# Will this change to a Trainium2 kernel pass its check?

The kernel runs 3 model parts in a row (aimv2, helium, llama1b) on the 8 cores of one Trainium2 chip. It is written with Tile and Bass and kept as a source tree under src/, which a build step joins into one file. The check builds it, runs it in the instruction-level simulator with the race detector on, and compares the outputs with a reference. The source before the change passes.

## The change

~~~diff
--- a/src/aimv2/stages.py
+++ b/src/aimv2/stages.py
@@ -2,9 +2,10 @@
 from src.aimv2 import config, front, loads
 from src.aimv2 import mlp as hidden
 from src.aimv2 import output as projection
-from src.common import norms
-from src.helium import fold
+from src.common import norms, pe
+from src.helium import angles, fold
 from src.helium import loads as h_loads
+from src.llama1b import loads as l_loads
 def attention(K):
     with K.section("aimv2_attention") as (nc, A, L, W, R):
         loads.first(nc, A, W, K.ins, K.table)
@@ -14,8 +15,12 @@
         loads.third(nc, A, W, K.ins)
         h_loads.small(nc, A, W, K.ins)
         front.run(nc, A, L, W, R)
+        angles.twice(nc, A, L, W)
     K.X.move(K.A["a_mixS"][:, :, :], K.A["a_mixT"][:, :], rearrange="R e (S t) -> S e R t", sizes=dict(R=8, S=8, t=64))
 def output(K):
+    with K.section("aimv2_wait") as (nc, A, L, W, R):
+        pe.warm(nc, A, L, 8)
+        angles.turn(nc, A, L, R)
     with K.section("aimv2_output") as (nc, A, L, W, R):
         n = projection.residual(nc, A, L, W, R)
         for g in range(2):
@@ -23,47 +28,63 @@
             if g == 0:
                 L.pe.hold(nc.sync, L.pe.n)
                 loads.fourth(nc, A, W, K.ins)
-                h_loads.raw(nc, A, W, K.ins, "q")
+                for name in ("q", "k", "v"):
+                    h_loads.raw(nc, A, W, K.ins, name)
+        pe.warm(nc, A, L, 2)
         n = projection.factor(nc, A, L, R, A["a_sq"], A["a_rs"][:, :], s, 1024, config.EPS)
         for h in range(2):
             projection.spread(nc, A, L, h, n)
-        fold.gains(nc, A, L, W)
         nc.scalar.preload_act_table_set("silu_and_others")
-        L.ends(A, pe="a_wo a_mixS a_sq ones consts", act="a_xrT a_x1 a_sq a_rs eps", dve="a_xrT a_x1 a_xg a_g a_rs h_g2 h_g")
+        L.ends(A, pe="a_wo a_mixS a_sq ones consts", act="a_xrT a_x1 a_sq a_rs eps", dve="a_xrT a_x1 a_xg a_g a_rs")
     for h in range(2):
         K.X.move(K.A[f"a_hmT{h}"][:, :, :, :], K.A[f"a_hm{h}"][:, :, :], repeat="R p k t -> S p R k t")
-def mlp(K, h, p):
-    with K.section(f"aimv2_mlp{h}{p}") as (nc, A, L, W, R):
-        n = 0
-        if p == 0:
-            for m in range(3):
-                n = hidden.up(nc, A, L, R, h, m)
-                if m == 0:
-                    L.pe.hold(nc.sync, L.pe.n)
-                    if h == 0:
-                        h_loads.raw(nc, A, W, K.ins, "k")
-                        h_loads.raw(nc, A, W, K.ins, "v")
-                        fold.chunks(nc, A, L, W, "q", range(8))
-                    else:
-                        h_loads.output(nc, A, W, K.ins)
-            L.ends(A, pe=f"a_wg a_wu a_hmT{h}", act=f"a_sil{h}", dve=f"a_sil{h}")
-            if h == 1:
-                nc.scalar.preload_act_table_set(norms.TABLES)
-        hidden.down(nc, A, L, R, h, p, n)
-        if p == 0 and h == 1:
-            fold.chunks(nc, A, L, W, "k", range(8))
-        if p == 1 and h == 1:
-            fold.chunks(nc, A, L, W, "v", range(8))
-        L.ends(A, pe=f"a_wd a_hid{h}", dve=f"a_hid{h}")
+    with K.section("helium_fold_q") as (nc, A, L, W, R):
+        fold.gains(nc, A, L, W)
+        fold.chunks(nc, A, L, W, "q", range(8))
+        L.ends(A, dve="h_g2 h_g")
+        pe.warm(nc, A, L, 10)
+def send(K, h, p):
     K.X.move(K.A[f"a_rp{h}{p}"][:, :, :, :], K.A[f"a_yp{h}{p}"][:, :, :, :].rearrange("p s k t -> p (s k t)"),
              rearrange="R p (S k t) -> S p R k t", sizes=dict(R=8, S=8, k=4, t=32))
-def close(K, h):
-    with K.section(f"aimv2_close{h}") as (nc, A, L, W, R):
+def down(K, h, p, fill=None):
+    with K.section(f"aimv2_down{h}{p}") as (nc, A, L, W, R):
+        hidden.down(nc, A, L, R, h, p, 0)
+        L.ends(A, pe=f"a_wd a_hid{h}")
+    send(K, h, p)
+def first_up(K):
+    with K.section("aimv2_up0") as (nc, A, L, W, R):
+        for m in range(3):
+            hidden.up(nc, A, L, R, 0, m)
+            if m == 1:
+                L.pe.hold(nc.sync, L.pe.n)
+                h_loads.output(nc, A, W, K.ins)
+                l_loads.small(nc, A, W, K.ins)
+                l_loads.cache(nc, A, W, K.ins, "K")
+                l_loads.weights(nc, A, W, K.ins)
+                l_loads.cache(nc, A, W, K.ins, "V")
+            if m < 2:
+                fold.chunks(nc, A, L, W, "k", range(4 * m, 4 * m + 4))
+        L.ends(A, pe="a_wg a_wu a_hmT0", act="a_sil0", dve="a_sil0 a_hid0")
+def second_up(K):
+    with K.section("aimv2_up1") as (nc, A, L, W, R):
+        for m in range(2):
+            hidden.up(nc, A, L, R, 1, m)
+            fold.chunks(nc, A, L, W, "v", range(4 * m, 4 * m + 4))
         for p in range(2):
-            s = closing.reduce(nc, A, L, R, h, p)
-        closing.norm(nc, A, L, R, h, s)
-        L.ends(A, pe=f"a_rp{h}0 a_rp{h}1 a_sq{h} ones consts", act=f"a_y{h} a_sq{h} a_rs{h} eps", dve=f"a_y{h} a_rs{h} a_x1")
-    K.X.move(K.A[f"a_uT{h}"][:, :, :, :], K.A[f"a_u{h}"][:, :, :], repeat="R p k t -> S p R k t")
+            s = closing.reduce(nc, A, L, R, 0, p)
+        hidden.up(nc, A, L, R, 1, 2)
+        nc.scalar.preload_act_table_set(norms.TABLES)
+        closing.norm(nc, A, L, R, 0, s)
+        L.ends(A, pe="a_wg a_wu a_hmT1 a_rp00 a_rp01 a_sq0 ones consts", act="a_sil1 a_y0 a_sq0 a_rs0 eps",
+               dve="a_sil1 a_hid1 a_y0 a_rs0 a_x1")
+    K.X.move(K.A["a_uT0"][:, :, :, :], K.A["a_u0"][:, :, :], repeat="R p k t -> S p R k t")
+def close(K):
+    with K.section("aimv2_close") as (nc, A, L, W, R):
+        for p in range(2):
+            s = closing.reduce(nc, A, L, R, 1, p)
+        closing.norm(nc, A, L, R, 1, s)
+        L.ends(A, pe="a_rp10 a_rp11 a_sq1 ones consts", act="a_y1 a_sq1 a_rs1 eps", dve="a_y1 a_rs1 a_x1")
+    K.X.move(K.A["a_uT1"][:, :, :, :], K.A["a_u1"][:, :, :], repeat="R p k t -> S p R k t")
 def rows(K, h):
     with K.section(f"aimv2_rows{h}") as (nc, A, L, W, R):
         closing.rows(nc, A, L, R, h)
--- a/src/helium/stages.py
+++ b/src/helium/stages.py
@@ -1,10 +1,7 @@
 from concourse import bass
-from src.helium import angles, attend as attention, output as projection, qkv, rope
-def prepare(K):
-    with K.section("helium_twice") as (nc, A, L, W, R):
-        angles.twice(nc, A, L, W)
-    with K.section("helium_angles") as (nc, A, L, W, R):
-        angles.turn(nc, A, L, R)
+from src.helium import attend as attention
+from src.helium import output as projection
+from src.helium import qkv, rope
 def part(K, p):
     with K.section(f"helium_qkv{p}") as (nc, A, L, W, R):
         a = qkv.pair(nc, A, L, R, p, 0, "act")
@@ -12,26 +9,23 @@
         rope.turn(nc, A, L, R, p, (a, d))
         qkv.values(nc, A, L, R, p, d)
         L.ends(A, pe=f"a_uT{p} h_fq h_fk h_fv h_qb consts", act="h_qb h_v", dve="h_qb h_t2 h_qr h_csT")
-def attend(K, i):
-    with K.section(f"helium_attend{i}") as (nc, A, L, W, R):
-        banks = attention.scores(nc, A, L, R, i, 0)
-        n = attention.weights(nc, A, L, R, i, banks)
-        n = attention.turn(nc, A, L, R, i, n)
-        attention.mix(nc, A, L, R, i, n, i == 0)
-        L.ends(A, pe=f"h_qr h_p{i} h_v h_pT{i} consts", act=f"h_p{i} h_stat{i} h_pT{i}", dve=f"h_p{i} h_stat{i} h_pT{i}")
+def weights(K, i):
+    with K.section(f"helium_weights{i}") as (nc, A, L, W, R):
+        attention.weights(nc, A, L, R, i, attention.scores(nc, A, L, R, i, 0))
+        L.ends(A, pe="h_qr consts", act=f"h_p{i} h_stat{i}", dve=f"h_p{i} h_stat{i}")
+def mix(K, i):
+    with K.section(f"helium_mix{i}") as (nc, A, L, W, R):
+        attention.mix(nc, A, L, R, i, attention.turn(nc, A, L, R, i, 0), i == 0)
+        L.ends(A, pe=f"h_p{i} h_v h_pT{i} consts", act=f"h_pT{i}", dve=f"h_pT{i}")
     if i == 0:
         K.X.move(K.A["h_scoutA"][:, :, :, :], K.A["h_scout"][:, :, :], repeat="R p h t -> S p R h t")
     K.X.move(K.A[f"h_mixA{i}"][:, :, :, :], K.A[f"h_mix{i}"][:, :, :], repeat="R p h t -> S p R h t")
-def first(K):
-    part(K, 0)
-    attend(K, 0)
-def second(K):
-    part(K, 1)
-def scout(K):
+def residual(K, blocks):
     with K.section("helium_residual") as (nc, A, L, W, R):
         column = bass.ds((nc.vector.partition_id() % 4) * 256, 256)
-        for i in range(3):
+        for i in blocks:
             projection.residual(nc, A, L, column, i)
+def scout(K):
     with K.section("helium_scout") as (nc, A, L, W, R):
         projection.scout(nc, A, L, R)
     K.X.move(K.A["h_x3A"][:, :, :, :], K.A["h_x3"][:, :, :], repeat="R p n t -> S p R n t")
--- a/src/llama1b/stages.py
+++ b/src/llama1b/stages.py
@@ -1,33 +1,38 @@
-from src.llama1b import cache, loads, mix, output as projection, project as projections, rope, scores
-def prepare(K):
-    with K.section("llama1b_loads") as (nc, A, L, W, R):
-        loads.small(nc, A, W, K.ins)
-        for which in ("K", "V"):
-            loads.cache(nc, A, W, K.ins, which)
-        loads.weights(nc, A, W, K.ins)
-        loads.output(nc, A, W, K.ins)
+from src.llama1b import cache, loads, mix as mixing
+from src.llama1b import output as projection
+from src.llama1b import project as projections
+from src.llama1b import rope, scores as scoring
+def constants(K):
+    with K.section("llama1b_constants") as (nc, A, L, W, R):
         cache.constants(nc, A, L)
-        cache.angles(nc, A, L, W)
+def keys(K):
+    with K.section("llama1b_keys") as (nc, A, L, W, R):
         n = [cache.pairs(nc, A, L, W, "K", c) for c in range(2)]
         for a in range(8):
             cache.turn(nc, A, L, R, a, "dve" if a % 2 else "act", n[a // 4])
+def values(K):
+    with K.section("llama1b_values") as (nc, A, L, W, R):
         for c in range(2):
             cache.pairs(nc, A, L, W, "V", c)
 def merge(K):
     with K.section("llama1b_merge") as (nc, A, L, W, R):
         for which in ("k", "v"):
             loads.side(nc, A, W, K.ins, which)
+        loads.output(nc, A, W, K.ins)
+        cache.angles(nc, A, L, W)
         for which in ("k", "v"):
             cache.merge(nc, A, L, W, which)
 def project(K):
     with K.section("llama1b_project") as (nc, A, L, W, R):
         n = rope.turn(nc, A, L, R, *projections.run(nc, A, L, R))
         rope.place(nc, A, L, R, n)
-def attend(K):
-    with K.section("llama1b_attend") as (nc, A, L, W, R):
-        new, old, n = scores.run(nc, A, L, R, 0)
-        n, d = scores.weights(nc, A, L, R, new, old, n)
-        mix.run(nc, A, L, R, mix.turn(nc, A, L, R, n), d)
+def weights(K):
+    with K.section("llama1b_weights") as (nc, A, L, W, R):
+        new, old, n = scoring.run(nc, A, L, R, 0)
+        scoring.weights(nc, A, L, R, new, old, n)
+def mix(K):
+    with K.section("llama1b_mix") as (nc, A, L, W, R):
+        mixing.run(nc, A, L, R, mixing.turn(nc, A, L, R, 0), 0)
 def output(K):
     with K.section("llama1b_output") as (nc, A, L, W, R):
         projection.parts(nc, A, L, R, 0)
--- a/src/schedule.py
+++ b/src/schedule.py
@@ -1,35 +1,47 @@
 from src.aimv2 import config as a_config
-from src.aimv2 import stages as a_stages
+from src.aimv2 import stages as aimv2
 from src.common import consts, kit
 from src.helium import config as h_config
-from src.helium import stages as h_stages
+from src.helium import stages as helium
 from src.llama1b import config as l_config
-from src.llama1b import stages as l_stages
+from src.llama1b import stages as llama
 def run(tc, ins, outs):
     K = kit.Kit(tc, ins, (consts.TENSORS, a_config.TENSORS, h_config.TENSORS, l_config.TENSORS))
     with K.exchanges():
-        a_stages.attention(K)
-        a_stages.output(K)
-        for h in range(2):
-            a_stages.mlp(K, h, 0)
-            a_stages.mlp(K, h, 1)
-        h_stages.prepare(K)
-        l_stages.prepare(K)
-        for h in range(2):
-            a_stages.close(K, h)
-            a_stages.rows(K, h)
-        h_stages.first(K)
-        h_stages.second(K)
-        h_stages.scout(K)
-        l_stages.merge(K)
-        h_stages.attend(K, 1)
-        h_stages.attend(K, 2)
-        l_stages.project(K)
-        l_stages.attend(K)
-        for i in range(3):
-            h_stages.output(K, i)
-        l_stages.output(K)
-        l_stages.total(K)
+        aimv2.attention(K)
+        llama.constants(K)
+        aimv2.output(K)
+        aimv2.first_up(K)
+        aimv2.down(K, 0, 0)
+        aimv2.down(K, 0, 1)
+        aimv2.second_up(K)
+        aimv2.down(K, 1, 0)
+        aimv2.down(K, 1, 1)
+        aimv2.rows(K, 0)
+        helium.part(K, 0)
+        aimv2.close(K)
+        helium.weights(K, 0)
+        helium.mix(K, 0)
+        aimv2.rows(K, 1)
+        llama.keys(K)
+        helium.residual(K, (0,))
+        helium.scout(K)
+        llama.merge(K)
+        helium.part(K, 1)
+        llama.project(K)
+        helium.weights(K, 1)
+        helium.weights(K, 2)
+        llama.weights(K)
+        helium.mix(K, 1)
+        helium.mix(K, 2)
+        helium.residual(K, (1, 2))
+        llama.values(K)
+        helium.output(K, 0)
+        llama.mix(K)
+        llama.output(K)
+        helium.output(K, 1)
+        helium.output(K, 2)
+        llama.total(K)
         nc = K.nc
         nc.sync.dma_start(out=outs[0][:, :].rearrange("(i p) n -> p i n", p=128), in_=K.A["a_y0A"][:, :, :])
         for i in range(3):
~~~

## Review

The change reorders sections across three models and splits Helium and Llama attention into separate sections. Which files does src hold, so that the memory placement, semaphores and section code can be found?

~~~text
$ wc -l src/*
    1 src/NAME
   35 src/aimv2/attend.py
   36 src/aimv2/close.py
   26 src/aimv2/config.py
   45 src/aimv2/front.py
   30 src/aimv2/loads.py
   42 src/aimv2/mlp.py
   35 src/aimv2/norm.py
   51 src/aimv2/output.py
   30 src/aimv2/qkv.py
   71 src/aimv2/stages.py
  206 src/build.py
   35 src/common/arena.py
   31 src/common/consts.py
    3 src/common/dtypes.py
    7 src/common/evac.py
   14 src/common/exchange.py
   26 src/common/kit.py
   34 src/common/lanes.py
   12 src/common/layout.py
   20 src/common/norms.py
   17 src/common/pe.py
   15 src/common/ring.py
   14 src/common/softmax.py
   23 src/common/stream.py
   16 src/helium/angles.py
   58 src/helium/attend.py
   17 src/helium/config.py
   21 src/helium/fold.py
   13 src/helium/loads.py
   27 src/helium/output.py
   29 src/helium/qkv.py
   25 src/helium/rope.py
   41 src/helium/stages.py
   34 src/llama1b/cache.py
   14 src/llama1b/config.py
   19 src/llama1b/loads.py
   32 src/llama1b/mix.py
   25 src/llama1b/output.py
   28 src/llama1b/project.py
   48 src/llama1b/rope.py
   36 src/llama1b/scores.py
   37 src/llama1b/stages.py
   14 src/main.py
   37 src/schedule.py
 1430 total
~~~

The list shows 1430 lines, with shared code in src/common. How does arena place memory?

~~~text
$ grep -rnE . src/common/arena.py
1:from src.common import layout
2:from src.common.dtypes import BF, F32
3:BASE = 16512
4:def width(shape, dtype):
5:    n = 2 if dtype == BF else 4
6:    for s in shape[1:]:
7:        n *= s
8:    return (n + 31) // 32 * 32
9:class Arena:
10:    def __init__(self, nc):
11:        self.nc, self.end, self.t, self.ready = nc, BASE, {}, {}
12:        self.banks = [nc.alloc_psum_tensor(f"bank{i}", (128, 512), F32) for i in range(8)]
13:    def place(self, name, shape, dtype=BF):
14:        t = self.nc.alloc_sbuf_tensor_at(name, tuple(shape), dtype, offset=self.end)
15:        self.end += width(shape, dtype)
16:        self.t[name] = t
17:        return t
18:    def plan(self, *tables):
19:        todo = {name: (shape, dtype) for table in tables for name, shape, dtype in table}
20:        for generations in layout.REGIONS:
21:            start = top = self.end
22:            for names in generations:
23:                self.end = start
24:                for name in names:
25:                    self.place(name, *todo.pop(name))
26:                top = max(top, self.end)
27:            self.end = top
28:        for name, (shape, dtype) in todo.items():
29:            self.place(name, shape, dtype)
30:    def __getitem__(self, name):
31:        return self.t[name]
32:    def f32(self, b):
33:        return self.banks[b][:, :]
34:    def bf16(self, b):
35:        return self.banks[b][:, :].bitcast(BF)
~~~

Arena places generations of tensors from layout.REGIONS at the same start, so tensors of different generations share bytes. Memory layout is unchanged by the diff. Which tensors share a region?

~~~text
$ grep -rnE . src/common/layout.py
1:REGIONS = (
2:    (("a_x", "a_hs", "a_hT", "a_wq", "a_wk", "a_wv", "a_qT", "a_kT", "a_v", "a_p", "a_pT", "a_mixT"),
3:     ("a_yp00", "a_yp01", "a_yp10", "a_yp11", "a_sil0", "a_sil1", "a_hid0", "a_hid1", "l_K2", "l_V", "l_w")),
4:    (("a_wo",),
5:     ("l_KT", "l_wo")),
6:    (("h_wq", "h_wk", "h_wv"),
7:     ("h_qb", "h_t2", "h_qr", "h_p0", "h_p1", "h_p2", "l_wk", "h_x2", "l_pT", "l_dg", "l_vx", "l_M", "l_kn")),
8:    (("l_K",),
9:     ("h_pT0", "h_pT1", "h_pT2", "l_p", "l_wv", "a_rows0")),
10:    (("a_wg", "a_wu", "a_wd"),
11:     ("l_V2", "l_yp", "l_y2", "l_qk", "l_v")),
12:)
~~~

How do lanes count and wait, and what does ends record?

~~~text
$ grep -rnE . src/common/lanes.py
1:from contextlib import contextmanager
2:class Lane:
3:    def __init__(self, home, name):
4:        self.home, self.sem, self.n, self.seen = home, home.tc.alloc_semaphore(name), 0, {}
5:    def up(self, ins, by=1):
6:        ins.then_inc(self.sem, by)
7:        self.n += by
8:        return self.n
9:    def hold(self, engine, n):
10:        if n > self.seen.get(engine.engine, 0):
11:            engine.wait_ge(self.sem, n)
12:            self.seen[engine.engine] = n
13:    def last(self, *tensors):
14:        self.home.done.setdefault((self.sem, self.n), []).extend(t[:] for t in tensors)
15:class Lanes:
16:    def __init__(self, tc, loads):
17:        self.tc, self.done = tc, None
18:        self.pe, self.act, self.dve, self.pool = (Lane(self, n) for n in ("pe", "act", "dve", "pool"))
19:        self.loads = [Lane(self, f"load{i}") for i in range(loads)]
20:    def ends(self, A, **names):
21:        for lane, text in names.items():
22:            getattr(self, lane).last(*(A[name] for name in text.split()))
23:    @contextmanager
24:    def section(self, name):
25:        lanes = [self.pe, self.act, self.dve, self.pool, *self.loads]
26:        for lane in lanes:
27:            lane.n, lane.seen = 0, {}
28:        self.done = {}
29:        with self.tc.tile_critical(name=name, done=self.done):
30:            yield
31:            for lane in lanes:
32:                if lane.n:
33:                    self.done.setdefault((lane.sem, lane.n), [])
34:        self.done = None
~~~

The lanes lines show a section wrapped in tile_critical with a done map of (semaphore, count) to tensors. Where do the libraries define tile_critical and the meaning of done?

~~~text
$ grep -rnE 'tile_critical|done=' docs
(library or docs, not printed)
~~~

The grep in docs pointed to docs/trainium-docs/programming-models/02-tile.md lines 118 to 165 on critical sections. What exactly does Tile wait for at the entry of a section with done, and what is left to the kernel?

~~~text
$ cat -n docs/trainium-docs/programming-models/02-tile.md | sed -n '114,182p'
(library or docs, not printed)
~~~

The doc page says Tile orders accesses to listed tensors and aliases across sections by the listed values, while order inside a body stays with the kernel. Since l_K shares bytes with h_pT0, which tensors do the Llama cache functions read and write?

~~~text
$ grep -rnE . src/llama1b/cache.py
1:from src.common import consts, evac, pe
2:def constants(nc, A, L):
3:    L.pool.up(nc.gpsimd.memset(A["l_Q"][:, :], 0.0))
4:    L.pool.up(nc.gpsimd.memset(A["l_ones"][:, :], 1.0))
5:    L.pool.last(A["l_Q"], A["l_ones"])
6:def angles(nc, A, L, W):
7:    W.hold(nc.gpsimd, ("l_cs", 0), ("l_cs", 1))
8:    for c in range(2):
9:        L.pool.up(nc.gpsimd.tensor_copy(out=A["l_cos"][:, c, :], in_=A["l_cs"][:, 0, :]))
10:        L.pool.up(nc.gpsimd.tensor_scalar_mul(A["l_sin"][:, c, :], A["l_cs"][:, 1, :], 1.0 if c else -1.0))
11:    L.pool.last(A["l_cs"], A["l_cos"], A["l_sin"])
12:def merge(nc, A, L, W, which):
13:    W.hold(nc.gpsimd, "l_w" + which)
14:    at = 256 if which == "k" else 320
15:    L.pool.up(nc.gpsimd.tensor_copy(out=A["l_w"][:, :, at:at + 64], in_=A["l_w" + which][:, :, :]))
16:    L.pool.last(A["l_w"], A["l_w" + which])
17:def pairs(nc, A, L, W, which, c):
18:    W.hold(nc.vector, ("l_" + which, c))
19:    src = A["l_" + which][:, 8 * c:8 * c + 8, :, :].rearrange("p (a two) j e -> p a two j e", two=2)
20:    n = L.dve.up(nc.vector.tensor_copy(out=A[f"l_{which}2"][:, 4 * c:4 * c + 4, :, :, :].rearrange("p a j two e -> p a two j e"), in_=src))
21:    L.dve.last(A["l_" + which], A[f"l_{which}2"])
22:    return n
23:def turn(nc, A, L, R, a, on, at):
24:    L.dve.hold(nc.tensor, at)
25:    bank = R.take(nc.tensor)
26:    out = A.f32(bank)
27:    n = L.pe.up(pe.turn(nc, [out[:, j * 128:(j + 1) * 128] for j in range(4)],
28:                        [A["l_K2"][:, a, j, :, :].rearrange("p two e -> p (two e)") for j in range(4)], consts.get(A, "ident")))
29:    lane = L.dve if on == "dve" else L.act
30:    L.pe.hold(nc.vector if on == "dve" else nc.scalar, n)
31:    evac.copy(nc, L, on, A["l_KT"][:, a, :], out)
32:    R.free(bank, lane)
33:    lane.last(A["l_KT"])
34:    L.pe.last(A["l_K2"], A["consts"])
~~~

The cache lines show that pairs reads l_K on vector and writes l_K2. The Llama load functions small, cache and weights move into aimv2_up0 in the change. Which tensors do they write?

~~~text
$ grep -rnE . src/llama1b/loads.py
1:def small(nc, A, W, ins):
2:    W.load("l_g", ins["llama1b_g_a"][:].rearrange("(r q n) -> q r n", r=8, n=2), part=A["l_g"][:, :].rearrange("q (r n) -> q r n", n=2))
3:    for c, name in enumerate(("llama1b_cos", "llama1b_sin")):
4:        W.load("l_cs", ins[name][0:1, :].to_broadcast((16, 32)), part=A["l_cs"][:, c, :], key=("l_cs", c))
5:def cache(nc, A, W, ins, which):
6:    src = ins[f"llama1b_{which.lower()}_past"][:, 0, :, :].rearrange("b (p j) e -> p b j e", j=4)
7:    for c in range(2):
8:        part = slice(8 * c, 8 * c + 8)
9:        W.load("l_" + which, src[:, part, :, :], part=A["l_" + which][:, part, :, :], key=("l_" + which, c))
10:def weights(nc, A, W, ins):
11:    for n in range(2):
12:        W.load("l_w", ins["llama1b_w_q"][:, :].rearrange("(r q n) m -> q n r m", r=8, n=2)[:, n, :, :], part=A["l_w"][:, n::2, 0:256], key=("l_w", n))
13:def side(nc, A, W, ins, which):
14:    W.load("l_w" + which, ins["llama1b_w_" + which][:, :].rearrange("(r q n) m -> q r (n m)", r=8, n=2),
15:           part=A["l_w" + which][:, :, :].rearrange("q (r n) m -> q r (n m)", n=2))
16:def output(nc, A, W, ins):
17:    w = ins["llama1b_w_o"][:, :].rearrange("(a p) n -> p a n", p=128)
18:    for c in range(2):
19:        W.load("l_wo", w[:, c, :], part=A["l_wo"][:, c, :], key=("l_wo", c))
~~~

loads.cache writes l_K. In the change llama.keys stands after helium.mix(K, 0), whose h_pT0 shares bytes with l_K. Does helium attend write h_pT0, and what does each split part wait for?

~~~text
$ grep -rnE . src/helium/attend.py
1:from concourse import mybir
2:from src.common import consts, evac, pe
3:ALU = mybir.AluOpType
4:ACT = mybir.ActivationFunctionType
5:X = mybir.AxisListType.X
6:def scores(nc, A, L, R, i, at):
7:    L.dve.hold(nc.tensor, at)
8:    n, tok, out = (i + 1) * 128, slice(i * 128, (i + 1) * 128), []
9:    for h in range(2):
10:        bank = R.take(nc.tensor)
11:        s = A.f32(bank)
12:        nc.tensor.matmul(s[:, 0:n], A["h_qr"][:, 1 + h, tok], A["h_qr"][:, 0, 0:n], start=True, stop=False)
13:        last = nc.tensor.matmul(s[:, tok], consts.get(A, "ident"), consts.get(A, "mask"), start=False, stop=True)
14:        out.append((bank, L.pe.up(last)))
15:    return out
16:def weights(nc, A, L, R, i, banks):
17:    n, st, e = (i + 1) * 128, A[f"h_stat{i}"], []
18:    for h, (bank, at) in enumerate(banks):
19:        s = A.f32(bank)[:, 0:n]
20:        L.pe.hold(nc.vector, at)
21:        m = L.dve.up(nc.vector.tensor_reduce(out=st[:, 0, h:h + 1], in_=s, axis=X, op=ALU.max, negate=True))
22:        L.dve.last(A.banks[bank])
23:        L.dve.hold(nc.scalar, m)
24:        e.append(L.act.up(nc.scalar.activation(out=A[f"h_p{i}"][:, h, :], in_=s, func=ACT.Exp, bias=st[:, 0, h:h + 1],
25:                                               accum_out=st[:, 1, h:h + 1])))
26:        R.free(bank, L.act)
27:    L.act.hold(nc.vector, e[1])
28:    r = L.dve.up(nc.vector.reciprocal(out=st[:, 2, :], in_=st[:, 1, :]))
29:    L.dve.hold(nc.vector, r)
30:    for h in range(2):
31:        p = A[f"h_p{i}"][:, h, :]
32:        n = L.dve.up(nc.vector.tensor_scalar(out=p, in0=p, scalar1=st[:, 2, h:h + 1], scalar2=None, op0=ALU.mult))
33:    return n
34:def turn(nc, A, L, R, i, at):
35:    L.dve.hold(nc.tensor, at)
36:    m, out = 2 * (i + 1), A[f"h_pT{i}"][:, :, :, :].rearrange("p j h t -> p (j h t)")
37:    for a in range(0, m, 4):
38:        blocks, bank = range(a, min(a + 4, m)), R.take(nc.tensor)
39:        n = L.pe.up(pe.turn(nc, [A.f32(bank)[:, (c - a) * 128:(c - a + 1) * 128] for c in blocks],
40:                            [A[f"h_p{i}"][:, c % 2, (c // 2) * 128:(c // 2) * 128 + 128] for c in blocks], consts.get(A, "ident")))
(58 lines in all)
~~~

Where in the rest of helium/attend.py is h_pT0 written, and on which engine?

~~~text
$ cat -n src/helium/attend.py | sed -n '38,58p'
38	        blocks, bank = range(a, min(a + 4, m)), R.take(nc.tensor)
39	        n = L.pe.up(pe.turn(nc, [A.f32(bank)[:, (c - a) * 128:(c - a + 1) * 128] for c in blocks],
40	                            [A[f"h_p{i}"][:, c % 2, (c // 2) * 128:(c // 2) * 128 + 128] for c in blocks], consts.get(A, "ident")))
41	        on = "dve" if a else "act"
42	        L.pe.hold(nc.vector if a else nc.scalar, n)
43	        evac.copy(nc, L, on, out[:, a * 128:blocks[-1] * 128 + 128], A.f32(bank)[:, 0:len(blocks) * 128])
44	        R.free(bank, L.dve if a else L.act)
45	    return L.act.n, L.dve.n
46	def mix(nc, A, L, R, i, at, scout):
47	    L.act.hold(nc.tensor, at[0])
48	    L.dve.hold(nc.tensor, at[1])
49	    bank = R.take(nc.tensor)
50	    out = A.f32(bank)[:, 0:256].rearrange("p (h t) -> p h t", h=2)
51	    n = L.pe.up(pe.group(nc, out, ((A["h_v"][:, j, :], A[f"h_pT{i}"][:, j, :, :]) for j in range(i + 1))))
52	    L.pe.hold(nc.vector, n)
53	    if scout:
54	        L.dve.up(nc.vector.tensor_copy(out=A["h_scout"][:, :, :], in_=out[:, :, 1:32:2]))
55	        L.dve.last(A["h_scout"])
56	    L.dve.up(nc.vector.tensor_copy(out=A[f"h_mix{i}"][:, :, :], in_=out))
57	    R.free(bank, L.dve)
58	    L.dve.last(A[f"h_mix{i}"])
~~~

attend.py passes h_pT0 to evac.copy as output, and the alias overlap of l_K with h_pT0 stands in the layout. How do the libraries' simulator messages describe a read whose bytes are unwritten or were last written through another tensor?

~~~text
$ grep -rnE '(another|other|different|previous) tensor|uninitialized (read|SBUF|memory)|stale (read|data)|unwritten' lib/concourse
(library or docs, not printed)
~~~

The grep in lib pointed to lib/concourse/bass_interp_rust.pyi line 462, on reads of unwritten bytes or another tensor's bytes. Under which setting does the simulator raise such an error?

~~~text
$ cat -n lib/concourse/bass_interp_rust.pyi | sed -n '450,478p'
(library or docs, not printed)
~~~

With the default setting the simulator raises on a read of bytes last written through another tensor. Whether the check keeps that default was not seen. Left open are the waits of helium/qkv.py, both rope.py files and norms.py. Does the check stop at the l_K read of llama.keys?

## Verdict

1. The change loads l_K in aimv2_up0 (diff; loads.py 9) and moves its reader, cache.pairs (cache.py 17-21), from llama1b_loads, before helium.first, to llama.keys, after helium.mix(K, 0).
2. layout.py 8-9 places l_K in one region with h_pT0, in different generations, and arena.py 20-25 starts both generations at the same offset; the change leaves it so. h_pT0 starts at the same offset as l_K, so they share bytes.
3. Before, pairs had read l_K when attend.py 43 wrote h_pT0. Now it writes between load and read. Across the edges of these sections Tile orders accesses to such aliases in program order (02-tile.md 153-154), so this is no race: pairs waits and finds foreign bytes. bass_interp_rust.pyi 461-463 says such a read raises by default.
4. Split Helium attention with a count of 0 for turn: h_p, which turn reads (attend.py 40), is listed at the end of helium_weights (diff), so Tile adds the waits; closed.
5. A cycle of waits through moves and load lanes was not excluded in full; open, likely harmless. Step 3 weighs most.

Forecast: bad read.

## The check

~~~text
tile_stack_aimv2_helium_llama1b.py: 43 modules, 1300 lines
E   concourse.bass_interp.WorkerFailure: Worker process crashed during simulation: 1 (exit code 1), 2 (exit code 1), 3 (exit code 1), 5 (exit code 1), 6 (exit code 1), 7 (exit code 1), 8 (exit code 1)
E   Worker 1 raised RuntimeError: Attempt to read data for sbuf tensor timed_kernel/l_K_136 (id: 48) accessed memory that's potentially conflicting with
E     - timed_kernel/h_pT0_137 (debug: Some(OpDebugInfo(OpDebugInfoData { op_name: None, tensorizer_id: None, filename: Some("tile_stack_aimv2_helium_llama1b.py"), lineno: Some(651), bass_funcname: Some("common_arena__Arena.place"), kernel_name: Some("test_tile_stack_aimv2_helium_llama1b:timed_kernel"), 
E    [len(self.mem_ids) = 140]
E   caused by RuntimeError: in instruction I-1416: OpDebugInfo(OpDebugInfoData { op_name: None, tensorizer_id: None, filename: Some("tile_stack_aimv2_helium_llama1b.py"), lineno: Some(1004), bass_funcname: Some("llama1b_cache__pairs"), kernel_name: Some("test_tile_stack_aimv2_helium_llama1b:timed_kernel"), 
E   (The other workers' errors are in this exception's `raised`, and on stderr.)
1 failed
~~~

## Finding the cause

The run confirmed the overlap: I-1416, in cache.pairs, read l_K where h_pT0 conflicts. a_rows0 lies on bytes of l_K too, so both are to get another place. Which sizes do the AIMv2 tensors have, so that room in another region or outside them can be found?

~~~text
$ grep -rnE . src/aimv2/config.py
1:from src.common.dtypes import BF, F32
2:EPS = 1e-5
3:NEXT_EPS = 1e-6
4:SCALE = 0.088388348
5:F_CHUNKS = ((0, 128), (128, 128), (256, 96))
6:TENSORS = [
7:    ("a_x", (128, 4, 1024), BF), ("a_xr", (64, 1024), BF), ("a_g2", (128, 2, 8), BF), ("a_g", (128, 2, 8), F32),
8:    ("a_wq", (128, 8, 128), BF), ("a_wk", (128, 8, 128), BF), ("a_wv", (128, 8, 128), BF),
9:    ("a_wo", (128, 8, 1024), BF), ("a_wg", (128, 8, 352), BF), ("a_wu", (128, 8, 352), BF), ("a_wd", (128, 3, 1024), BF),
10:    ("a_ss", (128, 8), F32), ("a_junk", (128, 1024), BF), ("a_hs", (128, 4, 1024), BF), ("a_hT", (128, 8, 512), BF),
11:    ("a_qT", (128, 512), BF), ("a_kT", (128, 512), BF), ("a_v", (128, 4, 128), BF),
12:    ("a_stat", (128, 4, 3), F32), ("a_p", (128, 4, 512), BF), ("a_pT", (128, 4, 512), BF),
13:    ("a_mixT", (128, 512), BF), ("a_mixS", (128, 8, 64), BF),
14:    ("a_xrT", (128, 8, 64), BF), ("a_x1", (128, 8, 64), F32), ("a_sq", (128, 8, 64), BF), ("a_xg", (128, 8, 64), F32),
15:    ("a_rs", (128, 64), F32),
16:]
17:for _h in range(2):
18:    TENSORS += [
19:        (f"a_hm{_h}", (128, 8, 32), BF), (f"a_hmT{_h}", (128, 8, 8, 32), BF),
20:        (f"a_sil{_h}", (128, 3, 256), BF), (f"a_hid{_h}", (128, 3, 256), BF),
21:        (f"a_y{_h}", (128, 8, 32), BF), (f"a_sq{_h}", (128, 8, 32), BF), (f"a_rs{_h}", (128, 32), F32),
22:        (f"a_u{_h}", (128, 8, 16 + 16 * _h), BF), (f"a_uT{_h}", (128, 8, 8, 16 + 16 * _h), BF), (f"a_rows{_h}", (32, 1024), BF),
23:    ]
24:    for _p in range(2):
25:        TENSORS += [(f"a_yp{_h}{_p}", (128, 8, 4, 32), BF), (f"a_rp{_h}{_p}", (128, 8, 4, 32), BF)]
26:TENSORS += [("a_y0A", (128, 4, 1024), BF)]
~~~

A new place may lie on bytes that are written again after the transfer of a_rows0 by K.X.move. What does remote_dma_broadcast_einops in lib/concourse/tile.py say of later writes to the source of a send?

~~~text
$ grep -rnE local_sem lib/concourse/tile.py
(library or docs, not printed)
~~~

Which constants tensors in src/common/consts.py add to the arena total?

~~~text
$ grep -rnE 'TENSORS|F32|BF' src/common/consts.py
3:from src.common.dtypes import BF, F32
11:TENSORS = [("consts", (128, TOTAL), BF), ("ones", (128, 128), BF), ("eps", (128, 2), F32)]
~~~

In Worker 1, the reader to fail was cache.pairs. Which accesses of a_wg, a_wu, a_wd and l_V2, tensors of the fifth region, stand in src, so that bytes free between their last and first use can be named?

~~~text
$ grep -rnE 'a_w[gud]|l_V2|l_yp|l_y2|l_qk|"l_v"' src
src/aimv2/stages.py:52:        L.ends(A, pe=f"a_wd a_hid{h}")
src/aimv2/stages.py:67:        L.ends(A, pe="a_wg a_wu a_hmT0", act="a_sil0", dve="a_sil0 a_hid0")
src/aimv2/stages.py:78:        L.ends(A, pe="a_wg a_wu a_hmT1 a_rp00 a_rp01 a_sq0 ones consts", act="a_sil1 a_y0 a_sq0 a_rs0 eps",
src/aimv2/config.py:9:    ("a_wo", (128, 8, 1024), BF), ("a_wg", (128, 8, 352), BF), ("a_wu", (128, 8, 352), BF), ("a_wd", (128, 3, 1024), BF),
src/aimv2/mlp.py:9:    for name in ("a_wg", "a_wu"):
src/aimv2/mlp.py:29:                            ((A["a_wd"][0:w, m, k::8], A[f"a_hid{h}"][0:w, m, :]) for m, (_, w) in enumerate(config.F_CHUNKS)))
src/aimv2/loads.py:23:    for name, to in (("gate", "a_wg"), ("up", "a_wu")):
src/aimv2/loads.py:29:    W.load("a_wd", down[0:256, :].rearrange("(m p) n -> p m n", p=128), part=A["a_wd"][:, 0:2, :], key=("a_wd", 0))
src/aimv2/loads.py:30:    W.load("a_wd", down[256:352, :], part=A["a_wd"][0:96, 2, :], key=("a_wd", 1))
src/schedule.py:49:        nc.sync.dma_start(out=outs[2][:, :], in_=K.A["l_y2"][:, :])
src/common/layout.py:10:    (("a_wg", "a_wu", "a_wd"),
src/common/layout.py:11:     ("l_V2", "l_yp", "l_y2", "l_qk", "l_v")),
src/llama1b/stages.py:39:    K.X.move(K.A["l_rp"][:, :], K.A["l_yp"][:, :], repeat="R b n -> S (R b) n")
src/llama1b/mix.py:20:        pairs = [(A["l_V2"][:, a, j, :, :].rearrange("p two e -> p (two e)"), A["l_pT"][:, j, cols]) for j in range(4)]
src/llama1b/mix.py:29:    L.pe.last(A["l_p"], A["l_V2"], A["l_pT"], A["l_vx"], A["l_dg"], A["consts"])
src/llama1b/config.py:8:    ("l_K", (128, 16, 4, 64), BF), ("l_V", (128, 16, 4, 64), BF), ("l_K2", (128, 8, 4, 2, 64), BF), ("l_V2", (128, 8, 4, 2, 64), BF),
src/llama1b/config.py:11:    ("l_qk", (16, 5, 64), BF), ("l_v", (16, 64), BF), ("l_Q", (128, 8 * PITCH), BF), ("l_kn", (128, 8), BF),
src/llama1b/config.py:13:    ("l_dg", (64, 64), BF), ("l_M", (128, 2, 16), BF), ("l_yp", (16, 2048), BF), ("l_rp", (128, 2048), BF), ("l_y2", (16, 2048), BF),
src/llama1b/output.py:9:        evac.copy(nc, L, on, A["l_yp"][:, cols], out)
src/llama1b/output.py:12:    L.act.last(A["l_yp"])
src/llama1b/output.py:13:    L.dve.last(A["l_yp"])
src/llama1b/output.py:21:        evac.copy(nc, L, on, A["l_y2"][:, cols], out)
src/llama1b/output.py:24:    L.act.last(A["l_y2"])
src/llama1b/output.py:25:    L.dve.last(A["l_y2"])
src/llama1b/rope.py:16:    v = L.dve.up(nc.vector.tensor_scalar(out=A["l_v"][:, :], in0=psum[:, 320:384], scalar1=A["l_rs"][:, :], scalar2=None, op0=ALU.mult))
src/llama1b/rope.py:19:    n = L.dve.up(nc.vector.tensor_tensor(out=A["l_qk"][:, :, :], in0=a[:, :, :, :].rearrange("p h c e -> p h (c e)"),
src/llama1b/rope.py:28:        last = nc.tensor.matmul(ps[:, g * 16:(g + 1) * 16], A["l_qk"][:, g, :], one, start=True, stop=True)
src/llama1b/rope.py:32:    v = L.pe.up(nc.tensor.matmul(vx, consts.get(A, "rep", 16), A["l_v"][:, :], start=True, stop=True))
src/llama1b/rope.py:45:    L.pe.last(A["l_qk"], A["l_v"], A["consts"])
src/llama1b/rope.py:47:    L.dve.last(*(A[x] for x in ("l_a", "l_b", "l_rs", "l_cos", "l_sin", "l_qk", "l_v", "l_Q", "l_kn")))
~~~

a_wg lies at bytes 0 to 5632 of region five and is last read by hidden.up in aimv2_up1; l_V2 is written by llama.values through cache.pairs (cache.py 20), a line that this list does not hold. The grep in lib/concourse/tile.py pointed to line 1122 on releasing in_ap. Does a later write to a send's source wait when local_sem is not named?

~~~text
$ cat -n lib/concourse/tile.py | sed -n '626,660p'
(library or docs, not printed)
~~~

Where do rows, mix, keys and values stand relative to each other in src/schedule.py?

~~~text
$ grep -rnE 'rows\(|helium\.mix|keys\(|values\(|merge\(|second_up|down\(' src/schedule.py
15:        aimv2.down(K, 0, 0)
16:        aimv2.down(K, 0, 1)
17:        aimv2.second_up(K)
18:        aimv2.down(K, 1, 0)
19:        aimv2.down(K, 1, 1)
20:        aimv2.rows(K, 0)
24:        helium.mix(K, 0)
25:        aimv2.rows(K, 1)
26:        llama.keys(K)
29:        llama.merge(K)
35:        helium.mix(K, 1)
36:        helium.mix(K, 2)
38:        llama.values(K)
~~~

The lines of tile.py showed that a send without local_sem gets a completion semaphore from Tile. The schedule lines showed rows(K, 0) at 20 and mix(K, 0) at 24 before keys at 26, and values at 38. Does the kernel pass once h_pT0 and a_rows0 lie on bytes that are free from aimv2_up1 to llama.values?

The message names a read of l_K, in llama1b_cache__pairs, instruction I-1416, where h_pT0 conflicts. layout.py 8-9 puts h_pT0 at offset 0 and a_rows0 at offset 6144 of the 8192 bytes of l_K. The change loads l_K in aimv2_up0 but calls llama.keys on line 26 of schedule.py, after aimv2.rows(K, 0) on line 20 (writes a_rows0, close.py 34) and helium.mix(K, 0) on line 24 (writes h_pT0, attend.py 43). Before, pairs stood in llama1b_loads, ahead of both. The late llama.keys line set it off. Cure: both names become a third generation of the fifth region, bytes 0 to 2048+512 = 2560, inside a_wg (8*352*2 = 5632 bytes, last read in aimv2_up1, line 17) and l_V2 (written by llama.values, line 38).

~~~diff
--- a/src/common/layout.py
+++ b/src/common/layout.py
@@ -6,8 +6,9 @@
     (("h_wq", "h_wk", "h_wv"),
      ("h_qb", "h_t2", "h_qr", "h_p0", "h_p1", "h_p2", "l_wk", "h_x2", "l_pT", "l_dg", "l_vx", "l_M", "l_kn")),
     (("l_K",),
-     ("h_pT0", "h_pT1", "h_pT2", "l_p", "l_wv", "a_rows0")),
+     ("h_pT1", "h_pT2", "l_p", "l_wv")),
     (("a_wg", "a_wu", "a_wd"),
-     ("l_V2", "l_yp", "l_y2", "l_qk", "l_v")),
+     ("l_V2", "l_yp", "l_y2", "l_qk", "l_v"),
+     ("a_rows0", "h_pT0")),
 )
 
~~~

The kernel likely passes: l_K keeps its bytes until pairs has read it, h_pT1, h_pT2, l_p and l_wv are written after llama.keys, and the regions keep their sizes, so memory does not grow. The remaining doubt is a wait cycle or another stale read after I-1416, which the stopped run could not show.

~~~text
tile_stack_aimv2_helium_llama1b.py: 43 modules, 1301 lines
Relative error of output 0 in the simulator: 3.955e-03
Relative error of output 1 in the simulator: 6.542e-03
Relative error of output 2 in the simulator: 7.873e-03
1 passed
~~~

The fix was run again with one part left out at a time (lines of the changed kernel):
- src/common/layout.py:9: needed; without it: E   KeyError: 'a_rows0'
- src/common/layout.py:11: needed; without it: E   AssertionError: SBUF tensor timed_kernel/l_rp_228 at offset=226912 size=4096 overflows SBUF (231008 > 229376)

## Why

In src/common/layout.py, h_pT0 and a_rows0 lay on bytes of l_K. The change loads l_K in aimv2_up0 but calls llama.keys, whose cache.pairs reads it, after aimv2.rows(K, 0) and helium.mix(K, 0), which write a_rows0 and h_pT0. The run stopped in cache.pairs at a read of l_K, potentially conflicting with h_pT0; with both tensors moved to the region of a_wg and l_V2, the kernel passed. The message does not name a_rows0, and the trials without one layout line ended in a KeyError and an SBUF overflow, so the part of a_rows0 is not isolated.

In these runs the kernel failed where h_pT0 was written over l_K between its load and its read by cache.pairs, and passed where that read came first, as before the change, or where h_pT0 and a_rows0 lay off l_K in the region of a_wg and l_V2.

Read before the verdict: docs/trainium-docs/programming-models/02-tile.md:114-182, src/helium/attend.py:38-58, lib/concourse/bass_interp_rust.pyi:450-478.
